# Will this change to a Trainium2 kernel pass its check?

The kernel runs 3 model parts in a row (unet, mamba780, pythia1b) on the 8 cores of one Trainium2 chip. It is written with Tile and Bass and kept as a source tree under src/, which a build step joins into one file. The check builds it, runs it in the instruction-level simulator with the race detector on, and compares the outputs with a reference. The source before the change passes.

## The change

~~~diff
--- a/src/mamba/project.py
+++ b/src/mamba/project.py
@@ -84,14 +84,13 @@
     a.wait_ge(k.dve, 26)
     a.activation(s.gate24[:], s.gate24[:], FN.Silu).then_inc(k.act, 1)
     silu(2)
-    ahead(k, FN.Exp, 2).then_inc(k.act, 1)
 def project(k, loads, rows):
     s = k.s
     x = [getattr(s, f"xf{n}")[:] for n in range(5)]
     with exchange.opened(k, [rows[0], s.bcall[:]], 2) as cc:
         exchange.piece(cc, 0, rows)
         done = {(k.pe, 24): [*x, s.sel5[:], s.wu[:], s.wz[:], s.wdb[:], s.dtap[:], s.btap[:], s.ones[:], s.identf[:], s.u[:], s.ub[:], s.sq[:], s.rt[:], s.xg[:], *k.whole(*range(8))],
-                (k.act, 15): [s.bcl[:]], (k.act, 20): [*x, s.spare[:], s.act3[:], s.gate24[:], s.dtv[:], s.sq[:], s.rbc[:], s.dtc[:], s.mhalf[:], *k.whole(0, 2, 7)],
+                (k.act, 15): [s.bcl[:]], (k.act, 19): [*x, s.spare[:], s.act3[:], s.gate24[:], s.dtv[:], s.sq[:], s.rbc[:], s.dtc[:], s.mhalf[:], *k.whole(0, 2, 7)],
                 (k.dve, 26): [*x, s.xg[:], s.gamf[:], s.u[:], s.ub[:], s.rem[:], s.run[:], s.parts[:], s.hi[:], s.rt[:], s.rbc[:], s.gate24[:], s.ones96[:], s.dtc[:], *k.whole(0, 4, 5, 6, 7)],
                 (k.pool, 1): [s.rt[:], s.mhalf[:]]}
         with k.tc.tile_critical(name="mamba_project", done=done):
--- a/src/mamba/tail.py
+++ b/src/mamba/tail.py
@@ -1,4 +1,5 @@
 from src.common import stream
+from src.common.tables import ahead
 from src.common.turn import turn
 from src.common.types import FN, OP
 from src.common.vectors import G_O
@@ -8,7 +9,7 @@
     nc, s = k.nc, k.s
     t, v, a = nc.tensor, nc.vector, nc.scalar
     every = [s.parts[:], s.pexp[:], s.act3[:], s.vdt[:], s.dtt[:], s.g24[:], s.ex24[:], s.m24[:], s.q24[:], s.ones[:], s.ident[:]]
-    done = {(k.pe, 8): [*every, s.bcall[:], s.nsel[:], s.negmask[:], s.dtv[:], s.identf[:], *k.whole(0, 2, 4, 5, 6)], (k.act, 1): [s.ex24[:], *k.whole(4)],
+    done = {(k.pe, 8): [*every, s.bcall[:], s.nsel[:], s.negmask[:], s.dtv[:], s.identf[:], *k.whole(0, 2, 4, 5, 6)], (k.act, 1): [s.ex24[:], s.spare[:], s.mhalf[:], *k.whole(4)],
             (k.dve, 11): [s.mg24[:]], (k.dve, 13): [*every, s.sel[:], s.w24[:], s.gate24[:], s.skipv[:], s.vm[:], s.ss24[:], *k.whole(0, 2, 5, 6)]}
     with k.tc.tile_critical(name="mamba_tail", done=done):
         stream.issue(k, done, loads, depth=4)
@@ -38,6 +39,7 @@
         for n in range(3):
             m = t.matmul(k.bank(6, 1, TAIL, 32), lhsT=s.ones[:, 0:1], rhs=s.q24[:, n, :], start=n == 0, stop=n == 2)
         m.then_inc(k.pe, 1)
+        ahead(k, FN.Exp, 2)
         a.wait_ge(k.pe, 1)
         a.activation(s.ex24[:], k.bank(4, 128, 3 * N), FN.Exp).then_inc(k.act, 1)
         v.tensor_tensor(s.pexp[:], s.parts[0:96, CUT:T].unsqueeze(1).broadcast_to([96, HEADS, TAIL]), s.sel[0:96, :, 0:TAIL], OP.mult).then_inc(k.dve, 1)
--- a/src/pythia/heads.py
+++ b/src/pythia/heads.py
@@ -40,7 +40,7 @@
     turn(k, k.bank(5, 128, B), s.pp[:, 0:S])
     t.wait_ge(k.dve, 11)
     t.matmul(k.bank(5, 128, B, 32), lhsT=s.ones[0:B, :], rhs=s.dg[:], start=True, stop=True).then_inc(k.pe, 1)
-    t.wait_ge(k.dve, 12)
+    t.wait_ge(k.dve, 13)
     for b in range(B):
         for e in range(2):
             m = t.matmul(k.bank(6, 128, 1, B * e + b), lhsT=s.val[:, b, 128 * e : 128 * e + 128], rhs=s.ptk[:, b : b + 1], start=True, stop=True)
@@ -74,12 +74,13 @@
     v.tensor_scalar(s.pp[:, 0 : S + 1], s.pex[:], s.sm[:, 2:3], None, OP.mult).then_inc(k.dve, 1)
     v.wait_ge(k.dve, 10)
     v.tensor_scalar(s.dg[:], s.ident[0:B, 0:B], s.pp[:, S : S + 1], None, OP.mult).then_inc(k.dve, 1)
+    v.wait_ge(k.pe, 7)
+    biased(s.up[:], 7, 0, UP, bu)
     v.wait_ge(k.pe, 8)
     v.tensor_copy(s.ptk[:], k.bank(5, 128, B)).then_inc(k.dve, 1)
     v.tensor_tensor(s.mixf[:], s.qkv[:, 4:6, :], k.bank(5, 128, B, 32).unsqueeze(1).broadcast_to([128, 2, B]), OP.mult).then_inc(k.dve, 1)
-    biased(s.up[:], 7, 0, UP, bu)
     v.wait_ge(k.pe, 9)
-    v.wait_ge(k.dve, 13)
+    v.wait_ge(k.dve, 14)
     v.tensor_tensor(s.mixk[:], s.mixf[:], k.bank(6, 128, 2 * B).rearrange("p (e b) -> p e b", b=B), OP.add).then_inc(k.dve, 1)
 def heads(k):
     nc, s = k.nc, k.s
@@ -94,6 +95,6 @@
         nc.scalar.wait_ge(k.dve, 8)
         nc.scalar.activation(s.pex[:], k.bank(6, B, S + 1), FN.Exp, bias=s.sm[:, 0:1], accum_out=s.sm[:, 1:2]).then_inc(k.act, 1)
         ahead(k, FN.Gelu_apprx_tanh)
-        nc.scalar.wait_ge(k.dve, 14)
+        nc.scalar.wait_ge(k.dve, 12)
         nc.scalar.activation(s.hid[:], s.up[:], FN.Gelu_apprx_tanh).then_inc(k.act, 1)
 
--- a/src/schedule.py
+++ b/src/schedule.py
@@ -33,11 +33,11 @@
 def mamba(k):
     m_pr.project(k, p_loads.hidden(k), proj.rows(k))
     m_in.local_moves(k)
+    gates.gate(k, 0)
     m_tail.tail(k, p_loads.head(k))
     m_out.send_tail(k)
-    gates.gate(k, 0)
+    gates.gate(k, 1)
     p_in.receive(k, m_out.tail)
-    gates.gate(k, 1)
     gates.gate(k, 2)
     gates.grams(k)
 def pythia(k):
~~~

## Review

The change places gate 0 ahead of tail and gate 1 ahead of receive. What does each gate read, write, and wait for in src/mamba/gates.py?

~~~text
$ cat -n src/mamba/gates.py | sed -n '1,80p'
1	from src.common.tables import ahead
2	from src.common.types import FN
3	from src.mamba.config import CHUNKS, ORDER, PAIRS, T
4	def gate(k, n):
5	    nc, s = k.nc, k.s
6	    done = {(k.pe, 1): [s.wz[:], s.xg[:]], (k.dve, 1): [s.rbc[:], *k.whole(2)], (k.act, 1): [s.gate[:], s.wtmp[:]]}
7	    with k.tc.tile_critical(name=f"mamba_gate{n}", done=done):
8	        for i, c in enumerate(ORDER):
9	            m = nc.tensor.matmul(k.bank(2 + n % 2, 128, T), lhsT=s.wz[:, c, 128 * n : 128 * n + 128], rhs=s.xg[:, c, :], start=i == 0, stop=i == CHUNKS - 1)
10	        m.then_inc(k.pe, 1)
11	        nc.vector.wait_ge(k.pe, 1)
12	        nc.vector.tensor_mul(s.wtmp[:], k.bank(2 + n % 2, 128, T), s.rbc[:]).then_inc(k.dve, 1)
13	        nc.scalar.wait_ge(k.dve, 1)
14	        nc.scalar.activation(s.gate[:, n, :], s.wtmp[:], FN.Silu).then_inc(k.act, 1)
15	def grams(k):
16	    nc, s = k.nc, k.s
17	    with k.tc.tile_critical(name="mamba_grams", done={(k.pe, 1): [s.bcall[:]], (k.act, 1): [s.gt[:], *k.whole(0)], (k.act, 2): [s.spare[:], s.mhalf[:]]}):
18	        for b, at, n in PAIRS:
19	            for q in range(4):
20	                m = nc.tensor.matmul(k.bank(0, 128, n, at), lhsT=s.bcall[:, q, 128 * b : 128 * b + 128], rhs=s.bcall[:, 4 + q, T - n : T], start=q == 0, stop=q == 3)
21	        m.then_inc(k.pe, 1)
22	        nc.scalar.wait_ge(k.pe, 1)
23	        nc.scalar.copy(s.gt[:], k.bank(0, 128, 768)).then_inc(k.act, 1)
24	        ahead(k, FN.Exp, 3).then_inc(k.act, 1)
~~~

The second side of the reorder is the tail section. Which banks, counts and waits does src/mamba/tail.py use before the change?

~~~text
$ cat -n src/mamba/tail.py | sed -n '1,80p'
1	from src.common import stream
2	from src.common.turn import turn
3	from src.common.types import FN, OP
4	from src.common.vectors import G_O
5	from src.mamba.config import CUT, HEADS, T, TAIL
6	N = HEADS * TAIL
7	def tail(k, loads):
8	    nc, s = k.nc, k.s
9	    t, v, a = nc.tensor, nc.vector, nc.scalar
10	    every = [s.parts[:], s.pexp[:], s.act3[:], s.vdt[:], s.dtt[:], s.g24[:], s.ex24[:], s.m24[:], s.q24[:], s.ones[:], s.ident[:]]
11	    done = {(k.pe, 8): [*every, s.bcall[:], s.nsel[:], s.negmask[:], s.dtv[:], s.identf[:], *k.whole(0, 2, 4, 5, 6)], (k.act, 1): [s.ex24[:], *k.whole(4)],
12	            (k.dve, 11): [s.mg24[:]], (k.dve, 13): [*every, s.sel[:], s.w24[:], s.gate24[:], s.skipv[:], s.vm[:], s.ss24[:], *k.whole(0, 2, 5, 6)]}
13	    with k.tc.tile_critical(name="mamba_tail", done=done):
14	        stream.issue(k, done, loads, depth=4)
15	        t.wait_ge(k.dve, 1)
16	        for b in range(3):
17	            out = k.bank(4, 128, N, N * b).rearrange("p (h t) -> p h t", h=HEADS)
18	            t.matmul(out, lhsT=s.ones[0:96, :], rhs=s.pexp[:], start=True, stop=False)
19	            m = t.matmul(out, lhsT=s.parts[:, 128 * b : 128 * b + 128], rhs=s.nsel[:].unsqueeze(2).broadcast_to([128, HEADS, TAIL]), start=False, stop=b < 2)
20	        t.matmul(out, lhsT=s.ident[:], rhs=s.negmask[:, 128 - TAIL : 128].unsqueeze(1).broadcast_to([128, HEADS, TAIL]), start=False, stop=True).then_inc(k.pe, 1)
21	        for b in range(3):
22	            m = turn(k, k.bank(6, 128, HEADS, 8 * b), s.dtv[0:HEADS, 128 * b : 128 * b + 128])
23	        m.then_inc(k.pe, 1)
24	        for b in range(3):
25	            for q in range(4):
26	                m = t.matmul(k.bank(3, 128, TAIL, TAIL * b), lhsT=s.bcall[:, q, 128 * b : 128 * b + 128], rhs=s.bcall[:, 4 + q, CUT:T], start=q == 0, stop=q == 3)
27	        m.then_inc(k.pe, 1)
28	        for b in range(3):
29	            for n in range(3):
30	                m = turn(k, k.bank(b, 128, 128, 128 * n), s.act3[:, n, 128 * b : 128 * b + 128])
31	            m.then_inc(k.pe, 1)
32	        t.wait_ge(k.dve, 8)
33	        for h in range(HEADS):
34	            for b in range(3):
35	                m = t.matmul(k.bank(5, 128, TAIL, TAIL * (h // 2))[64 * (h % 2) : 64 * (h % 2) + 64], lhsT=s.vdt[:, b, 64 * h : 64 * h + 64], rhs=s.m24[:, b, h, :], start=b == 0, stop=b == 2)
36	        m.then_inc(k.pe, 1)
37	        t.wait_ge(k.dve, 12)
38	        for n in range(3):
39	            m = t.matmul(k.bank(6, 1, TAIL, 32), lhsT=s.ones[:, 0:1], rhs=s.q24[:, n, :], start=n == 0, stop=n == 2)
40	        m.then_inc(k.pe, 1)
41	        a.wait_ge(k.pe, 1)
42	        a.activation(s.ex24[:], k.bank(4, 128, 3 * N), FN.Exp).then_inc(k.act, 1)
43	        v.tensor_tensor(s.pexp[:], s.parts[0:96, CUT:T].unsqueeze(1).broadcast_to([96, HEADS, TAIL]), s.sel[0:96, :, 0:TAIL], OP.mult).then_inc(k.dve, 1)
44	        v.wait_ge(k.pe, 2)
45	        v.tensor_copy(s.dtt[:], k.bank(6, 128, 24).rearrange("p (b h) -> p b h", h=8)[:, :, 0:HEADS]).then_inc(k.dve, 1)
46	        v.wait_ge(k.pe, 3)
47	        v.tensor_copy(s.g24[:], k.bank(3, 128, 3 * TAIL)).then_inc(k.dve, 1)
48	        v.wait_ge(k.dve, 2)
49	        for b in range(3):
50	            v.wait_ge(k.pe, 4 + b)
51	            v.tensor_tensor(s.vdt[:, b, :].rearrange("p (h e) -> p h e", h=HEADS), k.bank(b, 128, T).rearrange("p (h e) -> p h e", h=HEADS),
52	                            s.dtt[:, b, :].unsqueeze(2).broadcast_to([128, HEADS, 64]), OP.mult).then_inc(k.dve, 1)
53	        v.tensor_tensor(s.w24[:], s.act3[:, :, CUT:T], s.skipv[:].unsqueeze(2).broadcast_to([128, 3, TAIL]), OP.mult).then_inc(k.dve, 1)
54	        v.wait_ge(k.act, 1)
55	        v.wait_ge(k.dve, 3)
56	        v.tensor_tensor(s.m24[:], s.ex24[:], s.g24[:].unsqueeze(2).broadcast_to([128, 3, HEADS, TAIL]), OP.mult).then_inc(k.dve, 1)
57	        v.wait_ge(k.pe, 7)
58	        v.wait_ge(k.dve, 7)
59	        v.tensor_tensor(s.w24[:], s.w24[:], k.bank(5, 128, 3 * TAIL).rearrange("p (n t) -> p n t", n=3), OP.add).then_inc(k.dve, 1)
60	        v.wait_ge(k.dve, 9)
61	        v.tensor_mul(s.w24[:], s.w24[:], s.gate24[:]).then_inc(k.dve, 1)
62	        v.wait_ge(k.dve, 10)
63	        v.tensor_tensor(s.mg24[:], s.w24[:], s.vm[:, G_O : G_O + 3].unsqueeze(2).broadcast_to([128, 3, TAIL]), OP.mult).then_inc(k.dve, 1)
64	        v.tensor_mul(s.q24[:], s.w24[:], s.w24[:]).then_inc(k.dve, 1)
65	        v.wait_ge(k.pe, 8)
66	        v.tensor_copy(s.ss24[:], k.bank(6, 1, TAIL, 32)).then_inc(k.dve, 1)
~~~

The change also edits the attention heads. What are the counts on dve, pe and act through src/pythia/heads.py before the change?

~~~text
$ cat -n src/pythia/heads.py | sed -n '1,80p'
1	from src.common.tables import ahead
2	from src.common.turn import turn
3	from src.common.types import FN, OP, X
4	from src.common.vectors import COLS
5	from src.pythia.config import B, CHUNKS, S, SCALE, UP
6	def tensor_engine(k):
7	    s, t = k.s, k.nc.tensor
8	    def columns(n):
9	        w, e = (s.pq, s.pk, s.pv)[n // 2], n % 2
10	        for c in range(CHUNKS):
11	            m = t.matmul(k.bank(6 if n < 4 else 4, 128, B, B * (n % 4)), lhsT=w[:, c, 128 * e : 128 * e + 128], rhs=s.ha[:, c, :], start=c == 0, stop=c == CHUNKS - 1)
12	        return m
13	    def hidden(tiles):
14	        for n in tiles:
15	            for c in range(CHUNKS):
16	                m = t.matmul(k.bank(7, 128, B, B * n), lhsT=s.pup[:, c, 128 * n : 128 * n + 128], rhs=s.hm[:, c, :], start=c == 0, stop=c == CHUNKS - 1)
17	        return m
18	    for n in range(4):
19	        m = columns(n)
20	    m.then_inc(k.pe, 1)
21	    for n in (4, 5):
22	        m = columns(n)
23	    m.then_inc(k.pe, 1)
24	    t.wait_ge(k.dve, 1)
25	    t.matmul(k.bank(5, 128, 2 * B).rearrange("p (n b) -> p n b", b=B), lhsT=s.pswap[:], rhs=s.qkv[:, 0:4:2, :], start=True, stop=True).then_inc(k.pe, 1)
26	    hidden(range(0, 4)).then_inc(k.pe, 1)
27	    t.wait_ge(k.dve, 4)
28	    for b in range(B):
29	        for e in range(2):
30	            m = t.matmul(k.bank(5, 128, 1, b), lhsT=s.kt[:, e, b, :], rhs=s.qb[:, e, b : b + 1], start=e == 0, stop=e == 1)
31	    m.then_inc(k.pe, 1)
32	    hidden(range(4, 6))
33	    t.wait_ge(k.dve, 6)
34	    for e in range(2):
35	        t.matmul(k.bank(6, B, 1, S), lhsT=s.prod[:, e, :], rhs=s.onesf[:, 0:1], start=e == 0, stop=e == 1)
36	    t.wait_ge(k.dve, 7)
37	    turn(k, k.bank(6, B, S), s.st[:]).then_inc(k.pe, 1)
38	    hidden(range(6, 8)).then_inc(k.pe, 1)
39	    t.wait_ge(k.dve, 10)
40	    turn(k, k.bank(5, 128, B), s.pp[:, 0:S])
41	    t.wait_ge(k.dve, 11)
42	    t.matmul(k.bank(5, 128, B, 32), lhsT=s.ones[0:B, :], rhs=s.dg[:], start=True, stop=True).then_inc(k.pe, 1)
43	    t.wait_ge(k.dve, 12)
44	    for b in range(B):
45	        for e in range(2):
46	            m = t.matmul(k.bank(6, 128, 1, B * e + b), lhsT=s.val[:, b, 128 * e : 128 * e + 128], rhs=s.ptk[:, b : b + 1], start=True, stop=True)
47	    m.then_inc(k.pe, 1)
48	def vector_engine(k):
49	    s, v = k.s, k.nc.vector
50	    bq, bu = COLS["b_q"][0], COLS["b_up"][0]
51	    cos, sin = (s.vp[:, COLS[n][0] : COLS[n][0] + 1] for n in ("cos", "sin"))
52	    turned = s.qkv[:, 0:4:2, :]
53	    def biased(dst, bank, n0, n, b0):
54	        src = k.bank(bank, 128, B * n, B * n0).rearrange("p (n b) -> p n b", b=B)
55	        v.tensor_tensor(dst, src, s.vp[:, b0 : b0 + n].unsqueeze(2).broadcast_to([128, n, B]), OP.add).then_inc(k.dve, 1)
56	    v.wait_ge(k.pe, 1)
57	    biased(s.qkv[:, 0:4, :], 6, 0, 4, bq)
58	    v.wait_ge(k.pe, 3)
59	    v.tensor_scalar(s.rtmp[:], k.bank(5, 128, 2 * B).rearrange("p (n b) -> p n b", b=B), sin, None, OP.mult).then_inc(k.dve, 1)
60	    v.wait_ge(k.dve, 2)
61	    v.scalar_tensor_tensor(turned, turned, cos, s.rtmp[:], OP.mult, OP.add).then_inc(k.dve, 1)
62	    v.wait_ge(k.dve, 3)
63	    v.tensor_scalar(s.qb[:], s.qkv[:, 0:2, :], SCALE, None, OP.mult).then_inc(k.dve, 1)
64	    v.scalar_tensor_tensor(s.prod[:], s.qkv[:, 0:2, :], SCALE, s.qkv[:, 2:4, :], OP.mult, OP.mult).then_inc(k.dve, 1)
65	    v.wait_ge(k.pe, 2)
66	    biased(s.qkv[:, 4:6, :], 4, 0, 2, bq + 4)
67	    v.wait_ge(k.pe, 5)
68	    v.tensor_copy(s.st[:], k.bank(5, 128, B)).then_inc(k.dve, 1)
69	    v.wait_ge(k.pe, 6)
70	    v.reduce_max(s.sm[:, 0:1], k.bank(6, B, S + 1), axis=X, negate=True).then_inc(k.dve, 1)
71	    v.wait_ge(k.act, 1)
72	    v.reciprocal(s.sm[:, 2:3], s.sm[:, 1:2]).then_inc(k.dve, 1)
73	    v.wait_ge(k.dve, 9)
74	    v.tensor_scalar(s.pp[:, 0 : S + 1], s.pex[:], s.sm[:, 2:3], None, OP.mult).then_inc(k.dve, 1)
75	    v.wait_ge(k.dve, 10)
76	    v.tensor_scalar(s.dg[:], s.ident[0:B, 0:B], s.pp[:, S : S + 1], None, OP.mult).then_inc(k.dve, 1)
77	    v.wait_ge(k.pe, 8)
78	    v.tensor_copy(s.ptk[:], k.bank(5, 128, B)).then_inc(k.dve, 1)
79	    v.tensor_tensor(s.mixf[:], s.qkv[:, 4:6, :], k.bank(5, 128, B, 32).unsqueeze(1).broadcast_to([128, 2, B]), OP.mult).then_inc(k.dve, 1)
80	    biased(s.up[:], 7, 0, UP, bu)
~~~

The printed heads lines renumber the increments consistently: up is now dve 12, ptk 13, mixf 14. Hazards named: gate banks 2 and 3 against tail, and hid or up written earlier over shared bytes. Which offsets do the tiles of the gates, the tail and the heads take over src?

~~~text
$ grep -rnE '\("(up|hid|wtmp|gate|wz|xg|rbc|ex24|pexp|m24|vdt|dtt|g24|w24|q24|mg24|ptk|mixf|mixk|dg|pp|val|ss24|gate24|act3|parts|pup|kt|pex|prod|st|sm|gt)"' src
src/mamba/plan.py:3:    ("wz", "w_mamba", 0, (128, 12, 384), BF),
src/mamba/plan.py:12:    ("xg", "act", 0, (128, 12, 384), BF),
src/mamba/plan.py:14:    ("act3", "act", 10752, (128, 3, 384), BF),
src/mamba/plan.py:16:    ("gate", "act", 14592, (128, 3, 384), BF),
src/mamba/plan.py:17:    ("rbc", "act", 16896, (128, 384), F32),
src/mamba/plan.py:18:    ("parts", "act", 18432, (128, 384), BF),
src/mamba/plan.py:19:    ("vdt", "act", 19200, (128, 3, 384), BF),
src/mamba/plan.py:20:    ("gt", "act", 21504, (128, 768), BF),
src/mamba/plan.py:33:    ("dtt", "act", 40128, (128, 3, 6), F32),
src/mamba/plan.py:34:    ("pexp", "act", 40224, (96, 6, 24), BF),
src/mamba/plan.py:35:    ("gate24", "act", 40512, (128, 3, 24), F32),
src/mamba/plan.py:38:    ("g24", "act", 27648, (128, 3, 24), BF),
src/mamba/plan.py:39:    ("ex24", "act", 27808, (128, 3, 6, 24), BF),
src/mamba/plan.py:40:    ("m24", "act", 28672, (128, 3, 6, 24), BF),
src/mamba/plan.py:41:    ("w24", "act", 29536, (128, 3, 24), F32),
src/mamba/plan.py:42:    ("q24", "act", 29824, (128, 3, 24), BF),
src/mamba/plan.py:43:    ("mg24", "act", 29984, (128, 3, 24), BF),
src/mamba/plan.py:44:    ("ss24", "act", 30144, (1, 24), F32),
src/mamba/plan.py:51:    ("wtmp", "act", 33792, (128, 384), F32),
src/pythia/plan.py:9:    ("pup", "w_pythia", 24576, (128, 16, 1024), BF),
src/pythia/plan.py:12:    ("kt", "w_pythia", 65536, (128, 2, 24, 128), BF),
src/pythia/plan.py:13:    ("val", "w_mamba", 18432, (128, 24, 256), BF),
src/pythia/plan.py:25:    ("prod", "w_mamba", 31584, (128, 2, 24), F32),
src/pythia/plan.py:26:    ("st", "w_mamba", 31776, (128, 24), F32),
src/pythia/plan.py:27:    ("pex", "w_mamba", 31872, (24, 129), F32),
src/pythia/plan.py:28:    ("pp", "w_mamba", 32416, (24, 130), BF),
src/pythia/plan.py:29:    ("sm", "w_mamba", 32704, (24, 4), F32),
src/pythia/plan.py:30:    ("ptk", "w_mamba", 32736, (128, 24), BF),
src/pythia/plan.py:31:    ("dg", "w_mamba", 32800, (24, 24), BF),
src/pythia/plan.py:32:    ("mixf", "w_mamba", 32864, (128, 2, 24), F32),
src/pythia/plan.py:33:    ("mixk", "w_mamba", 33056, (128, 2, 24), BF),
src/pythia/plan.py:34:    ("hid", "w_mamba", 33152, (128, 8, 24), BF),
src/pythia/plan.py:35:    ("up", "w_pythia", 0, (128, 8, 24), F32),
~~~

The grep showed mamba tiles placed in src/mamba/plan.py, with gate at act 14592 and wtmp at act 33792. Which tiles share the bytes of wtmp and gate?

~~~text
$ cat -n src/mamba/plan.py | sed -n '1,80p'
1	from src.common.types import BF, F32
2	TENSORS = [
3	    ("wz", "w_mamba", 0, (128, 12, 384), BF),
4	    ("wmo", "w_mamba", 9216, (128, 24, 192), BF),
5	    ("wu", "w_mamba", 18432, (128, 12, 384), BF),
6	    ("wdt", "w_mamba", 33024, (128, 12, 6), BF),
7	    ("wdb", "w_mamba", 33184, (128, 12, 128), BF),
8	    *[(f"xf{n}", "late", 2560 + 1536 * n, (128, 2, 384), BF) for n in range(5)],
9	    ("mgall0", "late", 0, (128, 8, 384), BF),
10	    ("mgall1", "late", 6144, (128, 8, 384), BF),
11	    ("mgall2", "w_mamba", 0, (128, 8, 384), BF),
12	    ("xg", "act", 0, (128, 12, 384), BF),
13	    ("sel5", "w_unet", 15616, (26, 5, 128), BF),
14	    ("act3", "act", 10752, (128, 3, 384), BF),
15	    ("bcall", "w_unet", 4096, (32, 8, 384), BF),
16	    ("gate", "act", 14592, (128, 3, 384), BF),
17	    ("rbc", "act", 16896, (128, 384), F32),
18	    ("parts", "act", 18432, (128, 384), BF),
19	    ("vdt", "act", 19200, (128, 3, 384), BF),
20	    ("gt", "act", 21504, (128, 768), BF),
21	    *[(f"mloc{n}", "act", 23040 + 768 * n, (128, 384), BF) for n in range(3)],
22	    ("xres", "act", 25344, (128, 3, 192), BF),
23	    *[(f"y1_{n}", "act", 26496 + 384 * n, (128, 192), BF) for n in range(3)],
24	    ("u", "act", 27648, (128, 3, 400), BF),
25	    ("ub", "act", 30048, (128, 400), BF),
26	    ("bcl", "act", 30848, (32, 384), BF),
27	    ("sq", "act", 31648, (128, 4, 384), BF),
28	    ("dtv", "act", 34720, (96, 384), F32),
29	    ("run", "act", 36256, (96, 384), F32),
30	    ("rem", "act", 37792, (96, 384), F32),
31	    ("hi", "act", 39328, (96, 384), BF),
32	    ("rt", "act", 40096, (128, 8), F32),
33	    ("dtt", "act", 40128, (128, 3, 6), F32),
34	    ("pexp", "act", 40224, (96, 6, 24), BF),
35	    ("gate24", "act", 40512, (128, 3, 24), F32),
36	    ("xres24", "late", 10240, (24, 192), BF),
37	    ("ones96", "late", 10624, (96, 384), F32),
38	    ("g24", "act", 27648, (128, 3, 24), BF),
39	    ("ex24", "act", 27808, (128, 3, 6, 24), BF),
40	    ("m24", "act", 28672, (128, 3, 6, 24), BF),
41	    ("w24", "act", 29536, (128, 3, 24), F32),
42	    ("q24", "act", 29824, (128, 3, 24), BF),
43	    ("mg24", "act", 29984, (128, 3, 24), BF),
44	    ("ss24", "act", 30144, (1, 24), F32),
45	    ("mg24all", "act", 30240, (128, 8, 72), BF),
46	    ("ss24all", "act", 31392, (8, 24), F32),
47	    ("y1t", "act", 31488, (24, 192), BF),
48	    ("r24", "act", 31872, (24, 2), F32),
49	    ("dx", "act", 27648, (128, 2, 768), BF),
50	    ("mm", "act", 30720, (128, 2, 768), BF),
51	    ("wtmp", "act", 33792, (128, 384), F32),
52	    ("msq", "act", 35328, (128, 384), BF),
53	    ("ssrow", "act", 36096, (128, 9), F32),
54	    ("ssall", "const", 9504, (128, 8, 9), F32),
55	    ("r2", "act", 36160, (128, 6), F32),
56	]
~~~

Gate 1 writes bank 3 while its done entries name k.whole(2), so whole(2) may cover more than one bank. How are the banks allocated and grouped over src?

~~~text
$ grep -rnE 'banks|psum|tile_pool|place' src
src/main.py:23:    s = arena.place(nc, [consts.TENSORS, vectors.TENSORS, unet_plan.TENSORS, mamba_plan.TENSORS, pythia_plan.TENSORS])
src/main.py:24:    k = Kit(tc, ins, outs, s, arena.banks(nc))
src/pythia/cache.py:2:def turn_keys(k, first, last, banks):
src/pythia/cache.py:4:    n, ring = last - first, len(banks)
src/pythia/cache.py:5:    done = {(k.pe, n): [s.kn[:], s.ident[:]], (k.act, n - n // 2): [s.kt[:], *k.whole(*banks[0::2])], (k.dve, n // 2): [s.kt[:], *k.whole(*banks[1::2])]}
src/pythia/cache.py:8:            g, bank = first + i, banks[i % ring]
src/common/kit.py:4:    def __init__(self, tc, ins, outs, s, banks):
src/common/kit.py:5:        self.tc, self.nc, self.i, self.o, self.s, self.banks = tc, tc.nc, ins, outs, s, banks
src/common/kit.py:16:        tensor, first = self.banks[b]
src/common/kit.py:19:        return list({id(self.banks[b][0]): self.banks[b][0][:] for b in numbers}.values())
src/common/arena.py:18:def place(nc, plans):
src/common/arena.py:28:def banks(nc):
src/common/arena.py:31:        pair = nc.alloc_psum_tensor(f"bank{b}", [P, 1024], F32)
src/common/arena.py:33:    return out + [(nc.alloc_psum_tensor(f"bank{b}", [P, 512], F32), 0) for b in range(4, 8)]
src/build.py:3:The modules import each other as usual, by full path: "from src.common.arena import place", "from src.common import arena".
src/build.py:20:    return SRC.parent / (module.replace(".", "/") + ".py")
src/build.py:47:        self.prefix = "" if name == "src.main" else name.removeprefix("src.").replace(".", "_") + "__"
src/build.py:181:    def place(name):
src/build.py:186:                place(x)
src/build.py:191:            place(name)
src/build.py:195:        where.append((len(out), name.replace(".", "/") + ".py"))
~~~

Another hazard stands out: wtmp spans act 33792 plus 128-partition rows of 384 F32, 1536 bytes, to 35328, while dtv begins at act 34720 and tail line 22 still reads it, now after gate 0. How does src/common/arena.py turn offsets and regions into memory?

~~~text
$ cat -n src/common/arena.py | sed -n '1,40p'
1	from types import SimpleNamespace
2	from src.common.types import BF, F32, P
3	TOTAL = 212480
4	ZONES = {
5	    "w_unet": (0, 34560),
6	    "w_mamba": (34560, 36256),
7	    "w_pythia": (70816, 77824),
8	    "late": (148640, 12288),
9	    "const": (160928, 10752),
10	    "act": (171680, 40800),
11	}
12	SIZE = {BF: 2, F32: 4}
13	def width(shape, dtype):
14	    n = SIZE[dtype]
15	    for d in shape[1:]:
16	        n *= d
17	    return n
18	def place(nc, plans):
19	    nc.alloc_sbuf_tensor("slab_head", [P, 8], F32)
20	    base = nc.sbuf_base + (-nc.sbuf_base) % 128
21	    nc.alloc_sbuf_tensor("slab", [P, (TOTAL + 128) // 4], F32)
22	    s = SimpleNamespace()
23	    for name, zone, offset, shape, dtype in (row for plan in plans for row in plan):
24	        start, size = ZONES[zone]
25	        assert offset % 32 == 0 and offset + width(shape, dtype) <= size, (name, offset, width(shape, dtype), size)
26	        setattr(s, name, nc.alloc_sbuf_tensor_at(name, list(shape), dtype, offset=base + start + offset))
27	    return s
28	def banks(nc):
29	    out = []
30	    for b in (0, 2):
31	        pair = nc.alloc_psum_tensor(f"bank{b}", [P, 1024], F32)
32	        out += [(pair, 0), (pair, 512)]
33	    return out + [(nc.alloc_psum_tensor(f"bank{b}", [P, 512], F32), 0) for b in range(4, 8)]
~~~

The plan lines put wtmp at act 33792 and dtv at act 34720, both with four-byte cells. Which lines over src write or read dtv and wtmp, and which stand after gate 0 in the new order?

~~~text
$ grep -rnE '\b(dtv|wtmp)\b' src
src/mamba/gates.py:6:    done = {(k.pe, 1): [s.wz[:], s.xg[:]], (k.dve, 1): [s.rbc[:], *k.whole(2)], (k.act, 1): [s.gate[:], s.wtmp[:]]}
src/mamba/gates.py:12:        nc.vector.tensor_mul(s.wtmp[:], k.bank(2 + n % 2, 128, T), s.rbc[:]).then_inc(k.dve, 1)
src/mamba/gates.py:14:        nc.scalar.activation(s.gate[:, n, :], s.wtmp[:], FN.Silu).then_inc(k.act, 1)
src/mamba/tail.py:11:    done = {(k.pe, 8): [*every, s.bcall[:], s.nsel[:], s.negmask[:], s.dtv[:], s.identf[:], *k.whole(0, 2, 4, 5, 6)], (k.act, 1): [s.ex24[:], *k.whole(4)],
src/mamba/tail.py:22:            m = turn(k, k.bank(6, 128, HEADS, 8 * b), s.dtv[0:HEADS, 128 * b : 128 * b + 128])
src/mamba/project.py:94:                (k.act, 15): [s.bcl[:]], (k.act, 20): [*x, s.spare[:], s.act3[:], s.gate24[:], s.dtv[:], s.sq[:], s.rbc[:], s.dtc[:], s.mhalf[:], *k.whole(0, 2, 7)],
src/mamba/plan.py:28:    ("dtv", "act", 34720, (96, 384), F32),
src/mamba/plan.py:51:    ("wtmp", "act", 33792, (128, 384), F32),
src/mamba/steps.py:12:    k.nc.scalar.activation(k.s.dtv[:], k.s.rem[:], FN.Softplus, bias=k.s.dtc[:, 0:1]).then_inc(k.act, 1)
src/mamba/steps.py:16:    v.tensor_scalar(s.rem[:], s.dtv[:], s.dtc[:, 4:5], None, OP.mult).then_inc(k.dve, 1)
src/mamba/ssd.py:42:        a.activation(s.msq[:], s.wtmp[:], FN.Square).then_inc(k.act, 1)
src/mamba/ssd.py:56:        v.scalar_tensor_tensor(s.wtmp[:], s.act3[:, n, :], s.skipv[:, n : n + 1], k.bank(4 + n % 2, 128, T), OP.mult, OP.add).then_inc(k.dve, 1)
src/mamba/ssd.py:58:        v.tensor_mul(s.wtmp[:], s.wtmp[:], s.gate[:, n, :]).then_inc(k.dve, 1)
src/mamba/ssd.py:60:        v.tensor_scalar(getattr(s, f"mloc{n}")[:], s.wtmp[:], s.vm[:, G_O + n : G_O + n + 1], None, OP.mult).then_inc(k.dve, 1)
src/mamba/ssd.py:69:        inner = [s.dx[:], s.mm[:], s.wtmp[:], s.msq[:]]
~~~

The arena places tiles at fixed overlapping offsets, and tail line 22 is the one remaining reader of dtv after project. If dtv is overwritten before tail reads it, the verdict depends on how the simulator treats a read of bytes another tensor has written. Where in lib is a read of bytes written through another tensor reported?

~~~text
$ grep -rnE '(another tensor|other tensor|stale read|stale_read|StaleRead|now belongs|since been|uninitiali[sz]ed read|read of (un|stale|dead)|clobber)' lib/concourse
(library or docs, not printed)
~~~

The lib grep pointed to lib/concourse/bass_interp_rust.pyi line 462, a read check. What does that check raise, and by what rule?

~~~text
$ cat -n lib/concourse/bass_interp_rust.pyi | sed -n '440,485p'
(library or docs, not printed)
~~~

Which lines of docs describe the done map of tile_critical and its ordering of overlapping memory?

~~~text
$ grep -rnE 'done=|tile_critical|alloc_sbuf_tensor_at' docs
(library or docs, not printed)
~~~

The steps lines show ACT writing dtv at line 12 and the vector engine reading it at line 16. The comment at stub line 461 describes a check, on by default, that raises when a read meets unwritten bytes or bytes whose last writer was another tensor. The docs grep pointed to 02-tile.md lines 149 to 160: are aliases ordered?

~~~text
$ cat -n docs/trainium-docs/programming-models/02-tile.md | sed -n '138,166p'
(library or docs, not printed)
~~~

Page 02-tile.md says that for tensors with different names whose alloc_sbuf_tensor_at ranges share bytes, Tile keeps the accesses in order at the edges of a section with done=. The hazard that likely fires is the dtv overwrite by gate 0. Does the run of the changed kernel stop at that read?

## Verdict

1. schedule.py now puts gate 0 before tail and gate 1 before receive; the Exp table call moves from project to tail, and heads renumbers its vector increments.
2. Heads: up becomes dve 12, ptk 13, mixf 14, mixk 15, and the waits at 43, 82 and 97 follow. Vector waits for pe 7, which needs dve 7 at most. hid (w_mamba 33152 to 33536) lies beyond mixk. The heads hazard is closed.
3. Memory: wtmp covers act 33792 to 33792+1536=35328; dtv starts at 34720. tail.py 22 reads dtv[0:HEADS], all 384 columns. Gate 0 formerly wrote wtmp after that read; now gates.py 12 writes it before. The src grep for dtv shows steps.py 12 as its writer, so nothing refills it.
4. Race: Tile orders alloc_sbuf_tensor_at aliases at section edges, so tail's read waits for gate 0. The order is safe but reversed.
5. In its default setting, the simulator's read check raises for bytes last written through another tensor. The tail turn of dtv likely meets wtmp's bytes and stops as a bad read. Left open, with less weight: the other tiles that receive and gate 1 touch.

Forecast: bad read.

## The check

~~~text
tile_stack_unet_mamba780_pythia1b.py: 41 modules, 1608 lines
E   concourse.bass_interp.WorkerFailure: Worker process crashed during simulation: 1 (exit code 1), 2 (exit code 1), 3 (exit code 1), 4 (exit code 1), 5 (exit code 1), 6 (exit code 1), 7 (exit code 1), 8 (exit code 1)
E   Worker 1 raised RuntimeError: Attempt to read data for sbuf tensor timed_kernel/dtv_211 (id: 125) accessed memory that's potentially conflicting with
E     - timed_kernel/wtmp_234 (debug: Some(OpDebugInfo(OpDebugInfoData { op_name: None, tensorizer_id: None, filename: Some("tile_stack_unet_mamba780_pythia1b.py"), lineno: Some(1427), bass_funcname: Some("common_arena__place"), kernel_name: Some("test_tile_stack_unet_mamba780_pythia1b:timed_kernel"), 
E    [len(self.mem_ids) = 193]
E   caused by RuntimeError: in instruction I-2053: OpDebugInfo(OpDebugInfoData { op_name: None, tensorizer_id: None, filename: Some("tile_stack_unet_mamba780_pythia1b.py"), lineno: Some(136), bass_funcname: Some("common_turn__turn"), kernel_name: Some("test_tile_stack_unet_mamba780_pythia1b:timed_kernel"), 
E   (The other workers' errors are in this exception's `raised`, and on stderr.)
1 failed
~~~

## Finding the cause

The run stopped at tail's turn of dtv, whose bytes wtmp of gate 0 had written, as the message names. The tile run at act 36256 has dtv's size, so exchanging both places is a candidate cure. Which lines over src place tiles in the act zone beside them?

~~~text
$ grep -rnE '"act"' src
src/mamba/plan.py:12:    ("xg", "act", 0, (128, 12, 384), BF),
src/mamba/plan.py:14:    ("act3", "act", 10752, (128, 3, 384), BF),
src/mamba/plan.py:16:    ("gate", "act", 14592, (128, 3, 384), BF),
src/mamba/plan.py:17:    ("rbc", "act", 16896, (128, 384), F32),
src/mamba/plan.py:18:    ("parts", "act", 18432, (128, 384), BF),
src/mamba/plan.py:19:    ("vdt", "act", 19200, (128, 3, 384), BF),
src/mamba/plan.py:20:    ("gt", "act", 21504, (128, 768), BF),
src/mamba/plan.py:21:    *[(f"mloc{n}", "act", 23040 + 768 * n, (128, 384), BF) for n in range(3)],
src/mamba/plan.py:22:    ("xres", "act", 25344, (128, 3, 192), BF),
src/mamba/plan.py:23:    *[(f"y1_{n}", "act", 26496 + 384 * n, (128, 192), BF) for n in range(3)],
src/mamba/plan.py:24:    ("u", "act", 27648, (128, 3, 400), BF),
src/mamba/plan.py:25:    ("ub", "act", 30048, (128, 400), BF),
src/mamba/plan.py:26:    ("bcl", "act", 30848, (32, 384), BF),
src/mamba/plan.py:27:    ("sq", "act", 31648, (128, 4, 384), BF),
src/mamba/plan.py:28:    ("dtv", "act", 34720, (96, 384), F32),
src/mamba/plan.py:29:    ("run", "act", 36256, (96, 384), F32),
src/mamba/plan.py:30:    ("rem", "act", 37792, (96, 384), F32),
src/mamba/plan.py:31:    ("hi", "act", 39328, (96, 384), BF),
src/mamba/plan.py:32:    ("rt", "act", 40096, (128, 8), F32),
src/mamba/plan.py:33:    ("dtt", "act", 40128, (128, 3, 6), F32),
src/mamba/plan.py:34:    ("pexp", "act", 40224, (96, 6, 24), BF),
src/mamba/plan.py:35:    ("gate24", "act", 40512, (128, 3, 24), F32),
src/mamba/plan.py:38:    ("g24", "act", 27648, (128, 3, 24), BF),
src/mamba/plan.py:39:    ("ex24", "act", 27808, (128, 3, 6, 24), BF),
src/mamba/plan.py:40:    ("m24", "act", 28672, (128, 3, 6, 24), BF),
src/mamba/plan.py:41:    ("w24", "act", 29536, (128, 3, 24), F32),
src/mamba/plan.py:42:    ("q24", "act", 29824, (128, 3, 24), BF),
src/mamba/plan.py:43:    ("mg24", "act", 29984, (128, 3, 24), BF),
src/mamba/plan.py:44:    ("ss24", "act", 30144, (1, 24), F32),
src/mamba/plan.py:45:    ("mg24all", "act", 30240, (128, 8, 72), BF),
src/mamba/plan.py:46:    ("ss24all", "act", 31392, (8, 24), F32),
src/mamba/plan.py:47:    ("y1t", "act", 31488, (24, 192), BF),
src/mamba/plan.py:48:    ("r24", "act", 31872, (24, 2), F32),
src/mamba/plan.py:49:    ("dx", "act", 27648, (128, 2, 768), BF),
src/mamba/plan.py:50:    ("mm", "act", 30720, (128, 2, 768), BF),
src/mamba/plan.py:51:    ("wtmp", "act", 33792, (128, 384), F32),
src/mamba/plan.py:52:    ("msq", "act", 35328, (128, 384), BF),
src/mamba/plan.py:53:    ("ssrow", "act", 36096, (128, 9), F32),
src/mamba/plan.py:55:    ("r2", "act", 36160, (128, 6), F32),
src/pythia/plan.py:20:    ("pn", "act", 36288, (24, 1536), BF),
(67 lines in all)
~~~

The plan lines give run 384 F32 columns at act 36256, up to 37792, and pn begins at act 36288. Which lines over src read or write run and pn, and does any come before tail reads dtv?

~~~text
$ grep -rnE 's\.(run|pn|msq|ssrow|rem|hi|sq)\b|"pn"' src
src/mamba/intake.py:38:        k.nc.scalar.activation(k.s.sq[:, i % 4, :], chunk(k.s, c) if c < 10 else k.bank(c - 10, 128, T), FN.Square).then_inc(k.act, 1)
src/mamba/intake.py:42:        m = k.nc.tensor.matmul(k.bank(7, 128, 1, tt), lhsT=k.s.sq[:, i % 4, 128 * tt : 128 * tt + 128], rhs=k.s.ones[:, 0:1], start=i == 0 and tt == 0, stop=i == CHUNKS - 1,
src/mamba/project.py:63:    v.tensor_mul(s.rem[:], k.bank(6, 96, T), s.rbc[0:96]).then_inc(k.dve, 1)
src/mamba/project.py:92:        done = {(k.pe, 24): [*x, s.sel5[:], s.wu[:], s.wz[:], s.wdb[:], s.dtap[:], s.btap[:], s.ones[:], s.identf[:], s.u[:], s.ub[:], s.sq[:], s.rt[:], s.xg[:], *k.whole(*range(8))],
src/mamba/project.py:93:                (k.act, 15): [s.bcl[:]], (k.act, 19): [*x, s.spare[:], s.act3[:], s.gate24[:], s.dtv[:], s.sq[:], s.rbc[:], s.dtc[:], s.mhalf[:], *k.whole(0, 2, 7)],
src/mamba/project.py:94:                (k.dve, 26): [*x, s.xg[:], s.gamf[:], s.u[:], s.ub[:], s.rem[:], s.run[:], s.parts[:], s.hi[:], s.rt[:], s.rbc[:], s.gate24[:], s.ones96[:], s.dtc[:], *k.whole(0, 4, 5, 6, 7)],
src/mamba/steps.py:12:    k.nc.scalar.activation(k.s.dtv[:], k.s.rem[:], FN.Softplus, bias=k.s.dtc[:, 0:1]).then_inc(k.act, 1)
src/mamba/steps.py:16:    v.tensor_scalar(s.rem[:], s.dtv[:], s.dtc[:, 4:5], None, OP.mult).then_inc(k.dve, 1)
src/mamba/steps.py:18:    v.tensor_tensor_scan(s.run[:], s.ones96[:], s.rem[:], 0.0, OP.mult, OP.add).then_inc(k.dve, 1)
src/mamba/steps.py:20:    v.tensor_copy(s.parts[0:96], s.run[:]).then_inc(k.dve, 1)
src/mamba/steps.py:22:    v.tensor_tensor(s.rem[:], s.run[:], s.parts[0:96], OP.subtract).then_inc(k.dve, 1)
src/mamba/steps.py:24:    v.tensor_copy(s.parts[32:64], s.rem[32:64]).then_inc(k.dve, 1)
src/mamba/steps.py:25:    v.tensor_copy(s.hi[64:96], s.rem[64:96]).then_inc(k.dve, 1)
src/mamba/steps.py:27:    v.tensor_tensor(s.parts[64:96], s.rem[64:96], s.hi[64:96], OP.subtract).then_inc(k.dve, 1)
src/mamba/ssd.py:28:            m = t.matmul(k.bank(6, 128, 1, 3 * a + tt), lhsT=s.msq[:, 128 * tt : 128 * tt + 128], rhs=s.ones[:, 0:1], start=True, stop=True)
src/mamba/ssd.py:42:        a.activation(s.msq[:], s.wtmp[:], FN.Square).then_inc(k.act, 1)
src/mamba/ssd.py:63:    v.tensor_copy(s.ssrow[:], k.bank(6, 128, 9)).then_inc(k.dve, 1)
src/mamba/ssd.py:67:    src = [s.mloc0, s.mloc1, s.mloc2, s.ssrow]
src/mamba/ssd.py:69:        inner = [s.dx[:], s.mm[:], s.wtmp[:], s.msq[:]]
src/mamba/ssd.py:71:                (k.dve, 16): [*inner, s.gt[:], s.act3[:], s.skipv[:], s.gate[:], s.vm[:], s.ssrow[:], *k.whole(4, 5, 6)]}
src/pythia/intake.py:18:    used = [s.yg[:], s.lst[:], s.lmv[:], s.pn[:], s.hwa[:], s.hwm[:], s.vp[:]]
src/pythia/intake.py:19:    done = {(k.pe, 1): [s.pn[:], s.ident[:], s.ones[:], *k.whole(6)], (k.dve, 10): [s.ha[:]], (k.dve, 14): [s.hm[:], *used, *k.whole(5)], (k.pool, 1): [s.lmv[:], s.mhalf[:]]}
src/pythia/intake.py:33:        v.tensor_scalar(s.pn[:], s.yg[:, 0:1536], s.lmv[:, 0:1], s.lmv[:, 3:4], OP.subtract, OP.mult).then_inc(k.dve, 1)
src/pythia/intake.py:37:            m = turn(k, k.bank(5, 128, B, B * c), s.pn[:, 128 * c : 128 * c + 128])
src/pythia/plan.py:20:    ("pn", "act", 36288, (24, 1536), BF),
~~~

The schedule runs gate 1 ahead of receive, which was left open before, and receive may write pn. What do receive and norm in src/pythia/intake.py touch, and in which section is pn written?

~~~text
$ cat -n src/pythia/intake.py | sed -n '1,75p'
1	import concourse.bass as bass
2	from src.common import exchange, stream
3	from src.common.roots import inverse_root
4	from src.common.turn import turn
5	from src.common.types import OP
6	from src.common.vectors import COLS
7	from src.common.warm import busy
8	from src.pythia.config import B, EPS
9	def receive(k, make):
10	    s = k.s
11	    dst = s.yg[:, 0:1536].rearrange("b (r f) -> b r f", r=8)
12	    with exchange.opened(k, [dst], 1) as cc:
13	        make(k)
14	        exchange.gather(k, cc, [(dst, s.y1t[:], "R p f -> S p R f", None)])
15	def norm(k, loads):
16	    nc, s = k.nc, k.s
17	    v = nc.vector
18	    used = [s.yg[:], s.lst[:], s.lmv[:], s.pn[:], s.hwa[:], s.hwm[:], s.vp[:]]
19	    done = {(k.pe, 1): [s.pn[:], s.ident[:], s.ones[:], *k.whole(6)], (k.dve, 10): [s.ha[:]], (k.dve, 14): [s.hm[:], *used, *k.whole(5)], (k.pool, 1): [s.lmv[:], s.mhalf[:]]}
20	    with k.tc.tile_critical(name="pythia_norm", done=done):
21	        stream.issue(k, done, loads, [(k.dve, 1)])
22	        for c in range(3):
23	            v.bn_stats(s.lst[:, c, :], s.yg[:, 512 * c : 512 * c + 512]).then_inc(k.dve, 1)
24	        v.wait_ge(k.dve, 1)
25	        v.tensor_copy(s.lst[:, 3, :], s.lst[:, 0, :]).then_inc(k.dve, 1)
26	        v.wait_ge(k.dve, 4)
27	        v.bn_aggr(s.lmv[:, 0:2], s.lst[:]).then_inc(k.dve, 1)
28	        v.wait_ge(k.dve, 5)
29	        v.tensor_scalar(s.lmv[:, 2:3], s.lmv[:, 1:2], EPS, None, OP.add).then_inc(k.dve, 1)
30	        nc.gpsimd.wait_ge(k.dve, 6)
31	        inverse_root(k, s.lmv[:, 3:4], s.lmv[:, 2:3]).then_inc(k.pool, 1)
32	        v.wait_ge(k.pool, 1)
33	        v.tensor_scalar(s.pn[:], s.yg[:, 0:1536], s.lmv[:, 0:1], s.lmv[:, 3:4], OP.subtract, OP.mult).then_inc(k.dve, 1)
34	        busy(k, 8, 6)
35	        nc.tensor.wait_ge(k.dve, 7)
36	        for c in range(12):
37	            m = turn(k, k.bank(5, 128, B, B * c), s.pn[:, 128 * c : 128 * c + 128])
38	        m.then_inc(k.pe, 1)
39	        v.wait_ge(k.pe, 1)
40	        turned = k.bank(5, 128, 12 * B).rearrange("p (c b) -> p c b", b=B)
41	        for n, (dst, hw, g, b) in enumerate(((s.ha, s.hwa, "g_a", "b_a"), (s.hm, s.hwm, "g_m", "b_m"))):
42	            g0, b0 = COLS[g][0], COLS[b][0]
43	            for lo, hi in ((0, 12), (12, 16)):
44	                v.tensor_tensor(hw[:, lo:hi, :], turned[:, 0 : hi - lo, :], s.vp[:, g0 + lo : g0 + hi].unsqueeze(2).broadcast_to([128, hi - lo, B]), OP.mult).then_inc(k.dve, 1)
45	            v.wait_ge(k.dve, 9 + 3 * n)
46	            v.tensor_tensor(dst[:], hw[:], s.vp[:, b0 : b0 + 16].unsqueeze(2).broadcast_to([128, 16, B]), OP.add).then_inc(k.dve, 1)
47	        v.tensor_copy(s.yg[:, 1536:2048], s.yg[:, 0:512]).then_inc(k.dve, 1)
48	def residual(k):
49	    nc, s = k.nc, k.s
50	    for n, name in enumerate(("b_o", "b_down")):
51	        nc.sync.dma_start(out=s.bsl[:, n, :], in_=k.i["pythia1b_" + name][:].unsqueeze(0).broadcast_to([B, 256]))
52	    nc.sync.dma_start(out=s.xsl[:], in_=s.yg[:, bass.ds(k.pid * 256, 256)])
53	    with k.tc.tile_critical(name="pythia_residual", done={(k.dve, 2): [s.xb[:], s.bsl[:], s.xsl[:]]}):
54	        nc.vector.tensor_tensor(s.xb[:], s.bsl[:, 0, :], s.bsl[:, 1, :], OP.add).then_inc(k.dve, 1)
55	        nc.vector.wait_ge(k.dve, 1)
56	        nc.vector.tensor_tensor(s.xb[:], s.xb[:], s.xsl[:], OP.add).then_inc(k.dve, 1)
~~~

The schedule gives p_loads.hidden to project and p_loads.head to tail, and neither list was printed. Which tiles do these loads of src/pythia/loads.py fill while dtv is live?

~~~text
$ cat -n src/pythia/loads.py | sed -n '1,50p'
1	from src.common.loading import by_chunk
2	def cache(w, src):
3	    by_position = src[:, 0].rearrange("b s e -> s b e")
4	    return [(w, w[:, b : b + 8, :], by_position[:, b : b + 8, :]) for b in (0, 8, 16)]
5	def keys(k):
6	    return cache(k.s.kn, k.i["pythia1b_k_past"])
7	def queries(k):
8	    return by_chunk(k.s.pq, k.i["pythia1b_w_q"][:, :], 2)
9	def hidden(k):
10	    s, down = k.s, k.i["pythia1b_w_down"]
11	    return 1, by_chunk(s.pup, k.i["pythia1b_w_up"][:, :], 8) + by_chunk(s.pdown5, down[640:1024, :], 3) + by_chunk(s.pdown0, down[0:128, :], 1)
12	def head(k):
13	    return 13, by_chunk(k.s.pk, k.i["pythia1b_w_k"][:, :], 2) + by_chunk(k.s.pv, k.i["pythia1b_w_v"][:, :], 2)
14	def values(k):
15	    return 1, cache(k.s.val, k.i["pythia1b_v_past"]) + by_chunk(k.s.po, k.i["pythia1b_w_o"][:, :], 2)
16	def down(k):
17	    return 6, by_chunk(k.s.pdown1, k.i["pythia1b_w_down"][128:640, :], 4)
~~~

The schedule puts send_tail after tail and before gate 1, with m_out.tail handed to receive. Does src/mamba/output.py use tiles or banks that an exchange of run and dtv, or gate 1's new place, would disturb?

~~~text
$ cat -n src/mamba/output.py | sed -n '1,50p'
1	from src.common import exchange
2	from src.common.roots import inverse_root
3	from src.common.types import OP, X
4	from src.mamba.config import EPS, OUT, TAIL
5	INNER = 3072
6	def send_tail(k):
7	    s = k.s
8	    with exchange.opened(k, [s.mg24all[:], s.ss24all[:]], 2) as cc:
9	        exchange.gather(k, cc, [(s.mg24all[:], s.mg24[:].rearrange("p n t -> p (n t)"), "R p f -> S p R f", None), (s.ss24all[:], s.ss24[:], "R p f -> S (R p) f", None)])
10	def tail(k):
11	    nc, s = k.nc, k.s
12	    done = {(k.pe, 2): [s.mg24all[:], s.ss24all[:], s.onesf[:], s.wmo[:]], (k.dve, 2): [s.y1t[:], s.r24[:], s.xres24[:], *k.whole(6, 7)], (k.pool, 1): [s.r24[:], s.mhalf[:]]}
13	    with k.tc.tile_critical(name="mamba_tail_out", done=done):
14	        for c in range(24):
15	            m = nc.tensor.matmul(k.bank(6, TAIL, OUT), lhsT=s.mg24all[:, c // 3, TAIL * (c % 3) : TAIL * (c % 3) + TAIL], rhs=s.wmo[:, c, :], start=c == 0, stop=c == 23)
16	        m.then_inc(k.pe, 1)
17	        nc.tensor.matmul(k.bank(7, TAIL, 1), lhsT=s.ss24all[:], rhs=s.onesf[0:8, 0:1], start=True, stop=True).then_inc(k.pe, 1)
18	        nc.vector.wait_ge(k.pe, 2)
19	        nc.vector.tensor_scalar(s.r24[:, 0:1], k.bank(7, TAIL, 1), 1.0 / INNER, EPS, OP.mult, OP.add).then_inc(k.dve, 1)
20	        nc.gpsimd.wait_ge(k.dve, 1)
21	        inverse_root(k, s.r24[:, 1:2], s.r24[:, 0:1]).then_inc(k.pool, 1)
22	        nc.vector.wait_ge(k.pool, 1)
23	        nc.vector.scalar_tensor_tensor(s.y1t[:], k.bank(6, TAIL, OUT), s.r24[:, 1:2], s.xres24[:], OP.mult, OP.add).then_inc(k.dve, 1)
24	def scales(k):
25	    nc, s = k.nc, k.s
26	    done = {(k.pool, 1): [s.r2[:], s.mhalf[:]], (k.dve, 2): [s.ssall[:], s.r2[:]]}
27	    with k.tc.tile_critical(name="mamba_scales", done=done):
28	        nc.vector.reduce_sum(s.r2[:, 0:3], s.ssall[:].rearrange("p r f -> p (r f)").rearrange("p (q t) -> p t q", t=3), axis=X).then_inc(k.dve, 1)
29	        nc.vector.wait_ge(k.dve, 1)
30	        nc.vector.tensor_scalar(s.r2[:, 0:3], s.r2[:, 0:3], 1.0 / INNER, EPS, OP.mult, OP.add).then_inc(k.dve, 1)
31	        nc.gpsimd.wait_ge(k.dve, 2)
32	        inverse_root(k, s.r2[:, 3:6], s.r2[:, 0:3]).then_inc(k.pool, 1)
33	def rows(k, tt):
34	    return k.y1d[128 * tt : 128 * tt + 128, :]
35	def block(k, tt):
36	    nc, s = k.nc, k.s
37	    y = getattr(s, f"y1_{tt}")
38	    x = [s.mgall0, s.mgall1, s.mgall2]
39	    done = {(k.pe, 1): [*(m[:] for m in x), s.wmo[:]], (k.dve, 1): [y[:], s.r2[:], s.xres[:], *k.whole(2 * (tt % 2))]}
40	    with k.tc.tile_critical(name=f"mamba_out{tt}", done=done):
41	        for c in range(24):
42	            m = nc.tensor.matmul(k.bank(2 * (tt % 2), 128, OUT), lhsT=x[c % 3][:, c // 3, 128 * tt : 128 * tt + 128], rhs=s.wmo[:, c, :], start=c == 0, stop=c == 23)
43	        m.then_inc(k.pe, 1)
44	        nc.vector.wait_ge(k.pe, 1)
45	        nc.vector.scalar_tensor_tensor(y[:], k.bank(2 * (tt % 2), 128, OUT), s.r2[:, 3 + tt : 4 + tt], s.xres[:, tt, :], OP.mult, OP.add).then_inc(k.dve, 1)
46	    return rows(k, tt), y[:], "R p c -> S p (R c)", None
~~~

Receive calls m_out.tail without dtv, run or wtmp, and pn is written in norm line 33, behind yg. The first act grep was cut at 40 of 67 lines. Which unet tiles lie at act 34720 to 37792?

~~~text
$ grep -rnE '"act", .*(3[0-9][0-9][0-9][0-9]|\+)' src/unet
src/unet/plan.py:9:    *[(f"hb{n}", "act", 10240 + 2048 * n, (128, 2, 512), BF) for n in range(5)],
src/unet/plan.py:19:    ("pb", "act", 30976, (128, 512), BF),
src/unet/plan.py:20:    ("qtmp", "act", 30976, (64, 256), F32),
src/unet/plan.py:21:    ("nrm", "act", 32000, (128, 32), F32),
src/unet/plan.py:22:    ("xt", "act", 32128, (128, 4, 160), BF),
src/unet/plan.py:23:    ("q0", "act", 33408, (128, 512), BF),
src/unet/plan.py:24:    ("q1", "act", 34432, (128, 512), BF),
src/unet/plan.py:25:    ("qs", "act", 35456, (128, 256), BF),
src/unet/plan.py:26:    ("k0", "act", 35968, (128, 512), BF),
src/unet/plan.py:27:    ("k1", "act", 36992, (128, 512), BF),
src/unet/plan.py:28:    ("ks", "act", 38016, (128, 512), BF),
src/unet/plan.py:29:    ("negm", "act", 39040, (128, 12), BF),
src/unet/plan.py:30:    ("rec", "act", 39072, (128, 12), F32),
src/unet/plan.py:31:    ("vaug", "act", 39168, (128, 4, 3, 66), BF),
~~~

The loads lines fill pup, pdown5, pdown0, pk and pv, none of them in act by the plan lines. Does src/common place or use other act tiles through a name not printed so far?

~~~text
$ grep -rnE '"act",|alloc_sbuf|s\.(dtt|dtv|run)\b' src/common
src/common/kit.py:6:        self.pe, self.act, self.dve, self.pool = (tc.alloc_semaphore(n) for n in ("pe", "act", "dve", "pool"))
src/common/arena.py:19:    nc.alloc_sbuf_tensor("slab_head", [P, 8], F32)
src/common/arena.py:21:    nc.alloc_sbuf_tensor("slab", [P, (TOTAL + 128) // 4], F32)
src/common/arena.py:26:        setattr(s, name, nc.alloc_sbuf_tensor_at(name, list(shape), dtype, offset=base + start + offset))
~~~

The unet grep showed q1, qs, k0 and k1 within act 34432 to 38016, unet tiles on either place that the unet stage uses by their names; the common grep showed no further act tile. Does the kernel pass once dtv and run have exchanged their offsets in src/mamba/plan.py?

The message names a read of dtv that meets bytes last written through wtmp, inside turn, which src/mamba/tail.py line 22 issues. In src/mamba/plan.py wtmp takes act 33792 to 33792+384*4=35328, and dtv starts at act 34720. Gate 0 writes wtmp at src/mamba/gates.py line 12. The line gates.gate(k, 0) that the change set before m_tail.tail in src/schedule.py puts that write ahead of the read, and Tile keeps this order for aliases. The tile run, of equal size at act 36256, is accessed in src/mamba/steps.py lines 18 to 22, called from project, so exchanging both offsets keeps dtv, then 36256 to 37792, clear of wtmp.

~~~diff
--- a/src/mamba/plan.py
+++ b/src/mamba/plan.py
@@ -25,8 +25,8 @@
     ("ub", "act", 30048, (128, 400), BF),
     ("bcl", "act", 30848, (32, 384), BF),
     ("sq", "act", 31648, (128, 4, 384), BF),
-    ("dtv", "act", 34720, (96, 384), F32),
-    ("run", "act", 36256, (96, 384), F32),
+    ("dtv", "act", 36256, (96, 384), F32),
+    ("run", "act", 34720, (96, 384), F32),
     ("rem", "act", 37792, (96, 384), F32),
     ("hi", "act", 39328, (96, 384), BF),
     ("rt", "act", 40096, (128, 8), F32),
~~~

The kernel likely passes: gate 0 then writes wtmp over run, which project has finished with, and tail turns dtv from bytes that no section between project and tail writes. The earlier gates, the Exp table call and the renumbered heads waits stay as changed.

~~~text
tile_stack_unet_mamba780_pythia1b.py: 41 modules, 1608 lines
Relative error of output 0 in the simulator: 3.061e-03
Relative error of output 1 in the simulator: 4.607e-03
Relative error of output 2 in the simulator: 5.421e-03
1 passed
~~~

## Why

In src/mamba/plan.py, wtmp takes act 33792 to 35328 and dtv began at act 34720, so the two tiles shared 608 bytes per partition. The change to src/schedule.py put gates.gate(k, 0) ahead of m_tail.tail, so line 12 of src/mamba/gates.py wrote wtmp before line 22 of src/mamba/tail.py turned dtv. The failing run names a read of dtv, inside turn, that conflicts with wtmp. The patch exchanged only the offsets of dtv and run; with the new order of gates, the Exp move and the heads edits kept, the kernel passed. That bears out the overlap as the cause of this failure.

With dtv and wtmp on shared bytes, writing wtmp before tail's read of dtv failed, while writing it after that read, or placing the two on separate bytes, held.

Read before the verdict: src/mamba/gates.py:1-80, src/mamba/tail.py:1-80, src/pythia/heads.py:1-80, src/mamba/plan.py:1-80, src/common/arena.py:1-40, lib/concourse/bass_interp_rust.pyi:440-485, docs/trainium-docs/programming-models/02-tile.md:138-166.
